# Will this change to a Trainium2 kernel pass its check?

The kernel runs 4 model parts in a row (lintf, samvit, mingru, tinystar) on the 8 cores of one Trainium2 chip. It is written with Tile and Bass and kept as a source tree under src/, which a build step joins into one file. The check builds it, runs it in the instruction-level simulator with the race detector on, and compares the outputs with a reference. The source before the change passes.

## The change

~~~diff
--- a/src/common/stream.py
+++ b/src/common/stream.py
@@ -28,9 +28,6 @@
     def unpark(self, *names):
         for name in names:
             self.issue(self.parked.pop(name))
-    def aside(self, lane, dst, src, ready):
-        lane.after(ready)
-        return self.load([(dst, src)], lane.engine)
     def hold(self, mark):
         if mark is not None:
             self.nc.sync.wait_ge(mark.sem, mark.count)
--- a/src/schedule.py
+++ b/src/schedule.py
@@ -55,28 +55,28 @@
             nc.gpsimd.remote_dma_hostgen_rebase()
             k, mine = l_attend.stage(p)
             states = exchange.gather(p, "states", t("l.states"), t("l.mine").rearrange("p j f -> p (j f)"), mine)
-            p.stream.through("s.wv", after=states.here)
+            p.stream.through("s.wq", after=states.here)
             y = l_mlp.stage(p, l_mix.stage(p, k, states))
             s_attend.ahead(p)
             s_attend.prepare(p)
             warm.spin(p, 0, 4)
             rows = exchange.swap(p, "rows", t("l.pair")[:, 0, :], t("l.pair")[:, 1, :], y)
-            p.stream.through("s.down0", after=rows.here)
+            p.stream.through("s.up2", after=rows.here)
             qk, v = s_attend.stage(p, side, [y, rows.there])
             folds = m_windows.prepare(p)
             mT = s_scores.stage(p, qk, v)
             heads = exchange.swap(p, "heads", t("s.other"), t("s.mT").rearrange("p j r -> p (j r)"), mT)
-            p.stream.through("m.gate0", after=heads.here)
+            p.stream.through("m.wo1", after=heads.here)
             s_mlp.early(p, mT)
             part = s_mlp.stage(p, heads)
             exchange.to_first(p, "y0", [(slots.by_rank(p.gathered["y0"]), t("l.pair")[:, 1, :])], None)
             halves = exchange.scatter(p, "halves", t("s.halves"), t("s.part"), part, "R (m S j) c -> S (R m j) c", m=4, j=4)
-            p.stream.through("m.up0", after=halves.here)
+            p.stream.through("m.gate1", after=halves.here)
             doubled = t_keys.double(p)
             t_keys.turn(p, range(0, 5), (6, 7, 4, 5), doubled)
             piece, y1 = m_windows.stage(p, folds, halves.there)
             pieces = exchange.gather(p, "pieces", t("m.pieces"), t("m.piece").rearrange("p k r -> p (k r)"), piece)
-            p.stream.through("m.down0", after=pieces.here)
+            p.stream.through("m.up1", after=pieces.here)
             ready = ahead(p)
             t_keys.turn(p, range(5, 8), (4, 5, 6, 7), doubled)
             warm.spin(p, 1, 4)
--- a/src/tinystar/attend.py
+++ b/src/tinystar/attend.py
@@ -1,8 +1,9 @@
-from src.common.isa import ALU, FN, X, XY
+from src.common.isa import ALU, FN, XY
 from src.common.turn import bf16
 from src.tinystar import config as C
+from src.tinystar.query import keep_values, new_values
 from src.tinystar.residual import early
-SIZES = (384, 321)
+ODD = 321
 MIX = 3
 def scores(p, g, q, k):
     t, pair = p.t, p.pairs[1 + g]
@@ -11,15 +12,14 @@
         for half in range(2):
             lo = 64 * half
             lane = p.pe.after(q, k, p.bank[2 + 2 * g].free, p.bank[3 + 2 * g].free)
-            last = s == 3 and half == 1
-            m = (lane if last else lane.quiet).matmul(pair[out, half, 0:384], t("t.qq")[lo : lo + 64, b, :], t("t.kT")[lo : lo + 64, b, :, :].rearrange("p i n -> p (i n)"), start=True, stop=True)
-    return m
+            lane.quiet.matmul(pair[out, half, 0:384], t("t.qq")[lo : lo + 64, b, :], t("t.kT")[lo : lo + 64, b, :, :].rearrange("p i n -> p (i n)"), start=True, stop=True)
+    ones = t("ident")[0:1, 0:1].to_broadcast([1, 128])
+    return p.pe.after(p.voids).matmul(pair[:, 1, ODD:384], ones, t("t.void"), start=False, stop=True, skip_group_check=True)
 def highest(p, g, m):
     return p.dve.after(m).tensor_reduce(p.t("t.top")[:, g : g + 1], p.pairs[1 + g][:, :, 0:384], XY, ALU.max, negate=True)
 def raised(p, g, top):
     t, pair = p.t, p.pairs[1 + g]
-    for half, n in enumerate(SIZES):
-        m = p.act.after(top, p.zeros).activation(t("t.pr")[:, g, half, 0:n], pair[:, half, 0:n], FN.Exp, bias=t("t.top")[:, g : g + 1], accum_out=t("t.tot")[:, g, half : half + 1])
+    m = p.act.after(top).activation(t("t.pr")[:, g, :, :], pair[:, :, 0:384], FN.Exp, bias=t("t.top")[:, g : g + 1], accum_out=t("t.tot")[:, g : g + 1])
     p.bank[2 + 2 * g].free = p.bank[3 + 2 * g].free = m
     return m
 def weights(p, g, m):
@@ -31,15 +31,15 @@
         k = (lane if j == 5 else lane.quiet).transpose(dst[:, j, :], t("t.pr")[:, g, j % 2, a : a + 128], t("ident"))
     bank.free = p.dve.after(k).tensor_copy(t("t.prT")[:, g, :, :], dst)
     return bank.free
-def values(p, g, m, v):
+def values(p, g, m, v, blocks):
     t, out = p.t, p.bank[MIX].ap[:, 64 * g : 64 * g + 64]
-    for j in range(6):
+    for j in blocks:
         n = 128 if j < 5 else 65
         for s in range(C.PER_GROUP):
             b, rows = C.PER_GROUP * g + s, slice(C.PAD * s, C.PAD * s + C.PAD)
             lane = p.pe.after(m, p.stream.mark("t.vn"), v if j == 5 else None, p.bank[MIX].free)
-            last = j == 5 and s == 3
-            r = (lane if last else lane.quiet).matmul(out[rows, :], t("t.prT")[:n, g, j, rows], t("t.vn")[:n, b, j, :], start=j == 0, stop=j == 5)
+            last = j == 5 and s == 3 and g == C.GROUPS - 1
+            r = (lane if last else lane.quiet).matmul(out[rows, :], t("t.prT")[:n, g, j, rows], t("t.vn")[:n, b, j, :], start=j == 0, stop=j == 5, skip_group_check=True)
     return r
 def collected(p, m, inv):
     t, bank = p.t, p.bank[0]
@@ -58,14 +58,17 @@
 def stage(p, q, k, v):
     groups = range(C.GROUPS)
     raw = [scores(p, g, q, k) for g in groups]
+    new = new_values(p, v)
     tops = [highest(p, g, raw[g]) for g in groups]
     marks = [raised(p, g, tops[g]) for g in groups]
+    kept = [keep_values(p, part) for part in new]
     by_keys = [weights(p, 0, marks[0])]
     for g in groups:
         if g < 2:
             by_keys.append(weights(p, g + 1, marks[g + 1]))
-        m = values(p, g, by_keys[g], v)
+        values(p, g, by_keys[g], None, range(5))
+    for g in groups:
+        m = values(p, g, None, kept, (5,))
     early(p)
-    d = p.dve.after(marks[-1]).tensor_reduce(p.t("t.inv"), p.t("t.tot"), X, ALU.add)
-    return collected(p, m, p.dve.after(d).reciprocal(p.t("t.inv"), p.t("t.inv")))
+    return collected(p, m, p.dve.after(marks[-1]).reciprocal(p.t("t.inv"), p.t("t.tot")))
 
--- a/src/tinystar/config.py
+++ b/src/tinystar/config.py
@@ -2,6 +2,7 @@
 SCALE = 0.125
 SEQS = 12
 TOTAL = 96
+VOID = -32768.0
 GROUPS, PER_GROUP, PAD = 3, 4, 32
 GAIN_A, BIAS_A, GAIN_M, BIAS_M = range(4)
 TILES_A, TILES_M = 0, 24
--- a/src/tinystar/plan.py
+++ b/src/tinystar/plan.py
@@ -14,6 +14,7 @@
         ("t.rows", (4, 768), BF16),
         ("t.eighth", (2, 768), BF16),
         ("t.pick", (12, 96), F32),
+        ("t.void", (1, 63), BF16),
     ]),
     *pack("w4", 0, (FIRST, A), [
         ("t.kn", (128, 12, 6, 64), BF16),
@@ -39,7 +40,7 @@
         ("t.yT", (128, 6, 12), BF16),
         ("t.vnew", (12, 64), BF16),
         ("t.top", (128, 3), F32),
-        ("t.tot", (128, 3, 2), F32),
+        ("t.tot", (128, 3), F32),
         ("t.inv", (128, 3), F32),
         ("t.mix", (128, 3, 64), BF16),
         ("t.mT", (128, 6, 12), BF16),
--- a/src/tinystar/query.py
+++ b/src/tinystar/query.py
@@ -13,11 +13,12 @@
     p.bias_q = pool.after(m).tensor_scalar(bias, bias, C.SCALE, None, ALU.mult)
     pool.tensor_copy(t("t.swap")[:, 0:64], t("ident")[:, 64:128])
     pool.tensor_copy(t("t.swap")[:, 64:128], t("ident")[:, 0:64])
+    p.voids = pool.memset(t("t.void"), C.VOID)
     pool.after(p.stream.mark("t.pick")).tensor_copy(t("t.sel"), t("t.pick"))
 def prepare(p, free):
     pool, t = p.pool.after(free), p.t
     roots(p)
-    p.zeros = [pool.memset(t("t.qq"), 0.0), pool.memset(t("t.pr")[:, :, 1, 320:384], 0.0)]
+    p.zeros = pool.memset(t("t.qq"), 0.0)
 def affine(p, out, src, tiles, gain, bias, mark):
     four = p.t("t.cols")[:, tiles : tiles + 24].rearrange("p (k v) -> p k v", v=4)
     column = lambda v: four[:, :, v : v + 1].to_broadcast([128, 6, B])
@@ -64,5 +65,20 @@
     steps = rows_by(t("t.hT"), t("t.wv"), slice(0, 64)) + [bias_row(p, t("t.rows"), C.ROW_V, slice(0, 64), B)]
     v = chain(p, vb.ap[:B, 0:64], steps, [hT, vb.free, p.stream.mark("t.wv")])
     vb.free = p.act.after(v).copy(t("t.vnew"), vb.ap[:B, 0:64])
-    return p.stream.aside(p.act, t("t.vn")[64:65, :, 5, :], t("t.vnew"), [vb.free, p.stream.mark("t.vn")])
+    return vb.free
+def new_values(p, v):
+    t, marks = p.t, []
+    for bank, seqs in ((0, range(0, 8)), (1, range(8, B))):
+        for b in seqs:
+            lane = p.pe.after(v, p.bank[bank].free)
+            out = p.bank[bank].ap[64:65, (b % 8) * 64 : (b % 8) * 64 + 64]
+            m = (lane if b == seqs[-1] else lane.quiet).matmul(out, t("ident")[:B, b : b + 1], t("t.vnew"), start=True, stop=True)
+        marks.append((bank, seqs, m))
+    return marks
+def keep_values(p, part):
+    bank, seqs, m = part
+    src = p.bank[bank].ap[64:65, 0 : 64 * len(seqs)].rearrange("p (b e) -> p b e", e=64)
+    dst = p.t("t.vn")[64:65, seqs[0] : seqs[-1] + 1, 5, :]
+    p.bank[bank].free = p.act.after(m, p.stream.mark("t.vn")).copy(dst, src)
+    return p.bank[bank].free
 
~~~

## Review

No result has come yet. The change moves stream loads in src/schedule.py and rewrites the exponentials and the values in src/tinystar/attend.py. What does the schedule before the change do, stage by stage, and where do the through calls stand in it?

~~~text
$ cat -n src/schedule.py | sed -n '1,80p'
1	from contextlib import ExitStack
2	from src.common import consts, exchange, norm, outputs, slots, warm
3	from src.common.isa import ALU
4	from src.common.program import Program
5	from src.lintf import attend as l_attend
6	from src.lintf import loads as l_loads
7	from src.lintf import mix as l_mix
8	from src.lintf import mlp as l_mlp
9	from src.lintf import plan as l_plan
10	from src.mingru import config as m_config
11	from src.mingru import loads as m_loads
12	from src.mingru import mlp as m_mlp
13	from src.mingru import plan as m_plan
14	from src.mingru import scan as m_scan
15	from src.mingru import windows as m_windows
16	from src.samvit import attend as s_attend
17	from src.samvit import loads as s_loads
18	from src.samvit import mlp as s_mlp
19	from src.samvit import plan as s_plan
20	from src.samvit import scores as s_scores
21	from src.tinystar import attend as t_attend
22	from src.tinystar import keys as t_keys
23	from src.tinystar import loads as t_loads
24	from src.tinystar import mlp as t_mlp
25	from src.tinystar import plan as t_plan
26	from src.tinystar import query as t_query
27	from src.tinystar import total as t_total
28	PLAN = [*consts.PLAN, *slots.PLAN, *l_plan.PLAN, *s_plan.PLAN, *m_plan.PLAN, *t_plan.PLAN]
29	def fill(p, core):
30	    s_small, first, second = s_loads.batches(p, core)
31	    m_small, own, gate, up, down = m_loads.batches(p)
32	    t_small, keys, values, t_first, t_late = t_loads.batches(p, core)
33	    for small in (s_small, m_small, t_small):
34	        p.stream.park(small)
35	    for batches in (first, second, own[:3], keys, own[3:], gate, up, down, t_first, values, t_late):
36	        p.stream.add(batches)
37	def ahead(p):
38	    ready = m_scan.ahead(p)
39	    t_query.ahead(p)
40	    p.dve.after(p.stream.mark("t.vec")).tensor_scalar(p.t("t.eighth"), p.t("t.rows")[0:2, :], 0.125, None, ALU.mult)
41	    return ready
42	def run(tc, ins, outs):
43	    with ExitStack() as stack, tc.manual_schedule():
44	        p = Program(tc, ins, outs, PLAN, stack)
45	        t, nc = p.t, p.nc
46	        p.stream.add(l_loads.batches(p))
47	        side = nc.vector.snap(nc.vector.partition_id() // 4)
48	        p.gathered = slots.gathered(p)
49	        with p.section("stack"):
50	            p.stream.through("l.rows2")
51	            core = nc.sync.partition_id()
52	            fill(p, core)
53	            norm.roots(p)
54	            consts.make(p)
55	            nc.gpsimd.remote_dma_hostgen_rebase()
56	            k, mine = l_attend.stage(p)
57	            states = exchange.gather(p, "states", t("l.states"), t("l.mine").rearrange("p j f -> p (j f)"), mine)
58	            p.stream.through("s.wv", after=states.here)
59	            y = l_mlp.stage(p, l_mix.stage(p, k, states))
60	            s_attend.ahead(p)
61	            s_attend.prepare(p)
62	            warm.spin(p, 0, 4)
63	            rows = exchange.swap(p, "rows", t("l.pair")[:, 0, :], t("l.pair")[:, 1, :], y)
64	            p.stream.through("s.down0", after=rows.here)
65	            qk, v = s_attend.stage(p, side, [y, rows.there])
66	            folds = m_windows.prepare(p)
67	            mT = s_scores.stage(p, qk, v)
68	            heads = exchange.swap(p, "heads", t("s.other"), t("s.mT").rearrange("p j r -> p (j r)"), mT)
69	            p.stream.through("m.gate0", after=heads.here)
70	            s_mlp.early(p, mT)
71	            part = s_mlp.stage(p, heads)
72	            exchange.to_first(p, "y0", [(slots.by_rank(p.gathered["y0"]), t("l.pair")[:, 1, :])], None)
73	            halves = exchange.scatter(p, "halves", t("s.halves"), t("s.part"), part, "R (m S j) c -> S (R m j) c", m=4, j=4)
74	            p.stream.through("m.up0", after=halves.here)
75	            doubled = t_keys.double(p)
76	            t_keys.turn(p, range(0, 5), (6, 7, 4, 5), doubled)
77	            piece, y1 = m_windows.stage(p, folds, halves.there)
78	            pieces = exchange.gather(p, "pieces", t("m.pieces"), t("m.piece").rearrange("p k r -> p (k r)"), piece)
79	            p.stream.through("m.down0", after=pieces.here)
80	            ready = ahead(p)
~~~

The lines before show the through calls at 50, 58, 64, 69, 74 and 79 of src/schedule.py. How does src/common/stream.py issue batches, hold on a mark and hand out the semaphores of a load?

~~~text
$ cat -n src/common/stream.py | sed -n '1,60p'
1	from src.common.isa import F32
2	from src.common.lanes import Mark
3	RING = 32
4	IN_FLIGHT = 4_000_000
5	LARGE = 60_000
6	class Batch:
7	    def __init__(self, name, loads, queue="sync"):
8	        self.name, self.loads, self.queue = name, loads, queue
9	class Stream:
10	    def __init__(self, program):
11	        self.nc = program.nc
12	        self.ring = [program.tc.alloc_semaphore(f"load{i}") for i in range(RING)]
13	        self.order, self.issued, self.parked = [], 0, {}
14	        self.begin()
15	    def begin(self):
16	        self.count, self.live, self.done, self.flying = [0] * RING, {}, [], []
17	    def add(self, batches):
18	        self.order += batches
19	    def through(self, name, after=None):
20	        self.hold(after)
21	        while True:
22	            batch = self.order.pop(0)
23	            self.issue(batch)
24	            if batch.name == name:
25	                return
26	    def park(self, batches):
27	        self.parked |= {b.name: b for b in batches}
28	    def unpark(self, *names):
29	        for name in names:
30	            self.issue(self.parked.pop(name))
31	    def aside(self, lane, dst, src, ready):
32	        lane.after(ready)
33	        return self.load([(dst, src)], lane.engine)
34	    def hold(self, mark):
35	        if mark is not None:
36	            self.nc.sync.wait_ge(mark.sem, mark.count)
37	    def issue(self, batch):
38	        large = size_of(batch.loads[0][0]) >= LARGE
39	        groups = [[load] for load in batch.loads] if large else [batch.loads]
40	        self.live[batch.name] = [self.load(group, getattr(self.nc, batch.queue)) for group in groups]
41	    def load(self, loads, engine):
42	        slot = self.issued % RING
43	        self.issued += 1
44	        if self.count[slot]:
45	            engine.wait_ge(self.ring[slot], self.count[slot])
46	        self.count[slot] += 16 * len(loads)
47	        mark = Mark(self.ring[slot], self.count[slot])
48	        if engine is self.nc.sync:
49	            self.make_room(sum(size_of(dst) for dst, _ in loads), mark)
50	        for dst, src in loads:
51	            engine.dma_start(out=dst, in_=src).then_inc(self.ring[slot], 16)
52	        self.done += [(mark, dst) for dst, _ in loads]
53	        return mark
54	    def make_room(self, size, mark):
55	        while self.flying and sum(n for n, _ in self.flying) + size > IN_FLIGHT:
56	            _, oldest = self.flying.pop(0)
57	            self.nc.sync.wait_ge(oldest.sem, oldest.count)
58	        self.flying.append((size, mark))
59	    def mark(self, *names):
60	        return [self.live.get(n) for n in names]
~~~

src/common/stream.py line 60 shows that mark returns a list with None in the place of a batch not yet issued, so a mark taken before the load is issued gives its reader nothing to wait for; hold, at lines 34 to 36, puts its wait on the sync engine alone. Which lines of src name stream, through, unpark, mark, aside, live or done?

~~~text
$ grep -rnE 'stream\.|\baside\b|\.done\b|\.flying|\.live\b' src
src/tinystar/query.py:11:    m = columns(p, t("t.cols"), parts, 3, p.stream.mark("t.vec"), p.act)
src/tinystar/query.py:16:    pool.after(p.stream.mark("t.pick")).tensor_copy(t("t.sel"), t("t.pick"))
src/tinystar/query.py:40:    p.doubled = p.dve.after(p.stream.mark("t.wk")).tensor_copy(t("t.wk")[:, :, 1, :], t("t.wk")[:, :, 0, :])
src/tinystar/query.py:43:        q = chain(p, qb.ap[:, j * B : j * B + B], cols_by(t("t.hT"), t("t.wq"), slice(j * 128, j * 128 + 128)), [hT, p.stream.mark("t.wq")])
src/tinystar/query.py:65:    v = chain(p, vb.ap[:B, 0:64], steps, [hT, vb.free, p.stream.mark("t.wv")])
src/tinystar/query.py:67:    return p.stream.aside(p.act, t("t.vn")[64:65, :, 5, :], t("t.vnew"), [vb.free, p.stream.mark("t.vn")])
src/tinystar/mlp.py:12:    m = turned_product(p, p.bank[1], t("t.wo"), [(k, t("t.mT")[:, k, :]) for k in range(6)], B, 6, [mT, p.stream.mark("t.wo")], onto=True)
src/tinystar/mlp.py:29:    hid = up_gelu(p, t("t.hid"), x, t("t.up"), t("t.cols"), C.BIAS_UP, (0, 1, 2), h2s.there, [p.stream.mark("t.up")] * 3, per_bank=1)
src/tinystar/mlp.py:32:        steps = [(t("t.sel"), t("t.x1")[:, C.COLS[c]]), bias_row(p, t("t.eighth"), C.ROW_DOWN, C.COLS[c], C.TOTAL)] + [(t("t.hid")[:, j, :], t("t.down")[:, j, C.COLS[c]], hid[j], p.stream.mark("t.down")) for j in range(3)]
src/tinystar/attend.py:40:            lane = p.pe.after(m, p.stream.mark("t.vn"), v if j == 5 else None, p.bank[MIX].free)
src/tinystar/keys.py:8:            lane = p.pe.after(ready, p.stream.mark("t.kn"), bank.free)
src/tinystar/keys.py:15:    return p.dve.after(p.stream.mark("t.kn")).tensor_copy(t("t.kn")[64:128, :, 5, :], t("t.kn")[0:64, :, 5, :])
src/samvit/mlp.py:18:        chain(p, out, steps, [p.bank[2].free, p.bank[3].free, p.stream.mark("s.own")], part="first")
src/samvit/mlp.py:23:        x1 = chain(p, out, [(other[:, k, :], t("s.far")[:, k, C.COLS[c]]) for k in range(3)], [heads.there, p.stream.mark("s.far")], part="next")
src/samvit/mlp.py:45:    p.stream.unpark("m.vec", "t.vec")
src/samvit/mlp.py:49:    hid = up_gelu(p, t("s.hid"), t("s.h2T"), t("s.up"), t("s.cols"), C.BIAS_UP, (0, 1, 6, 7), h2, [p.stream.mark("s.up0", "s.up1", "s.up2")] * 3)
src/samvit/mlp.py:53:        steps += [(t("s.hid")[:, j, :], t("s.down")[:, j, C.COLS[c]], hid[j], p.stream.mark(f"s.down{j // 6}")) for j in range(12)]
src/samvit/attend.py:13:    columns(p, p.t("s.cols"), parts, 1, p.stream.mark("s.vec"), p.act)
src/samvit/attend.py:17:    p.dve.after(p.stream.mark("s.rows")).tensor_scalar(t("s.half")[:2, :], t("s.rows")[:2, :], 0.5, None, ALU.mult)
src/samvit/attend.py:21:    chain(p, bank.ap[:, 0:384], steps, [bank.free, p.stream.mark("s.hank")], part="first")
src/samvit/attend.py:46:        q = chain(p, qb.ap[:, 0:128], cols_by(t("s.hT"), t("s.wq"), s), [hT, p.stream.mark("s.wq"), qb.free])
src/samvit/attend.py:48:        k = chain(p, kb.ap[:, 0:128], cols_by(t("s.hT"), t("s.wk"), s), [p.stream.mark("s.wk"), kb.free])
src/samvit/attend.py:51:    v = chain(p, vb.ap[:, 0:384], rows_by(t("s.hT"), t("s.wv"), slice(0, 384)) + [bias_row(p, t("s.rows"), C.ROW_V, slice(0, 384), 128)], [p.stream.mark("s.wv", "s.rows"), vb.free])
src/schedule.py:34:        p.stream.park(small)
src/schedule.py:36:        p.stream.add(batches)
src/schedule.py:40:    p.dve.after(p.stream.mark("t.vec")).tensor_scalar(p.t("t.eighth"), p.t("t.rows")[0:2, :], 0.125, None, ALU.mult)
src/schedule.py:46:        p.stream.add(l_loads.batches(p))
src/schedule.py:50:            p.stream.through("l.rows2")
src/schedule.py:58:            p.stream.through("s.wv", after=states.here)
src/schedule.py:64:            p.stream.through("s.down0", after=rows.here)
src/schedule.py:69:            p.stream.through("m.gate0", after=heads.here)
src/schedule.py:74:            p.stream.through("m.up0", after=halves.here)
src/schedule.py:79:            p.stream.through("m.down0", after=pieces.here)
src/schedule.py:86:            p.stream.through("t.vn", after=trail.here)
src/common/stream.py:16:        self.count, self.live, self.done, self.flying = [0] * RING, {}, [], []
src/common/stream.py:31:    def aside(self, lane, dst, src, ready):
src/common/stream.py:40:        self.live[batch.name] = [self.load(group, getattr(self.nc, batch.queue)) for group in groups]
src/common/stream.py:52:        self.done += [(mark, dst) for dst, _ in loads]
src/common/stream.py:55:        while self.flying and sum(n for n, _ in self.flying) + size > IN_FLIGHT:
src/common/stream.py:56:            _, oldest = self.flying.pop(0)
(64 lines in all)
~~~

The order of the batches decides which loads now move across a hold, and src/schedule.py lines 30 to 36 take them from loads modules. Hazard one: a load that moves before a different hold may overwrite live memory or follow its reader's mark. In what order does src/samvit/loads.py list s.wq, s.wk, s.wv, s.own, s.far, s.up and s.down?

~~~text
$ cat -n src/samvit/loads.py | sed -n '1,40p'
1	from concourse import bass
2	from src.common.stream import Batch
3	from src.common.vectors import pieces, tall_loads, tiled, wide_loads
4	from src.samvit import config as C
5	def batches(p, core):
6	    i, t = (lambda n: p.ins["samvit_" + n]), p.t
7	    w = lambda name, src: Batch("s." + name, list(zip((t("s." + name)[:, 0:4, :], t("s." + name)[:, 4:6, :]), tiled(i(src), joined=True))))
8	    half = core // 4
9	    halves = i("w_o").rearrange("(a k p) n -> a p k n", a=2, p=128)
10	    pick = lambda a: halves[bass.ds(a, 1), :, :, :].rearrange("a p k n -> (a p) k n")
11	    up, down = tiled(i("w_up")), tiled(i("w_down"))
12	    small = [
13	        Batch("s.vec", wide_loads([i(n) for n in C.WIDE], t("s.wide")) + tall_loads([i(n) for n in C.TALL], t("s.tall")) + wide_loads([i("b_up")], t("s.bias")), "scalar"),
14	        Batch("s.rows", wide_loads([i(n) for n in C.ROWS], t("s.rows")), "scalar"),
15	    ]
16	    first = [
17	        Batch("s.hank", [(t("s.hank"), bass.AP(i("pos_bias").tensor, 384, [[1, 32], [1023, 6], [1, 224]]))]),
18	        w("wq", "w_q"),
19	        w("wk", "w_k"),
20	        w("wv", "w_v"),
21	        Batch("s.own", [(t("s.own"), pick(half))]),
22	        Batch("s.far", [(t("s.far"), pick(1 - half))]),
23	        *[Batch(f"s.up{c}", pieces(t("s.up"), up, 2 * c, 2 * c + 2, 1)) for c in range(3)],
24	    ]
25	    return small, first, [
26	        *[Batch(f"s.down{c}", pieces(t("s.down"), down, 6 * c, 6 * c + 6, 2)) for c in range(2)],
27	    ]
~~~

All loads of the change get a later hold, since through now stops earlier at each place the change touches. Hazards: marks taken too early, PSUM group starts in bank 3, PE writes in banks 0 and 1. What do the banks and the waits of the query stage look like?

~~~text
$ cat -n src/tinystar/query.py | sed -n '1,70p'
1	from src.common.isa import ALU, FN
2	from src.common.mm import bias_col, bias_row, chain, cols_by, rows_by
3	from src.common.norm import centred, roots, statistics
4	from src.common.turn import bf16
5	from src.common.vectors import JOINED, REPEATED, SIX, columns, hidden
6	from src.tinystar import config as C
7	B = C.SEQS
8	def ahead(p):
9	    t, pool = p.t, p.pool
10	    parts = [(t("t.wide"), JOINED), (t("t.wide"), SIX), (t("t.tall"), [slice(0, 128)]), (t("t.bias"), hidden(3))]
11	    m = columns(p, t("t.cols"), parts, 3, p.stream.mark("t.vec"), p.act)
12	    bias = t("t.cols")[:, C.BIAS_Q : C.BIAS_Q + 6]
13	    p.bias_q = pool.after(m).tensor_scalar(bias, bias, C.SCALE, None, ALU.mult)
14	    pool.tensor_copy(t("t.swap")[:, 0:64], t("ident")[:, 64:128])
15	    pool.tensor_copy(t("t.swap")[:, 64:128], t("ident")[:, 0:64])
16	    pool.after(p.stream.mark("t.pick")).tensor_copy(t("t.sel"), t("t.pick"))
17	def prepare(p, free):
18	    pool, t = p.pool.after(free), p.t
19	    roots(p)
20	    p.zeros = [pool.memset(t("t.qq"), 0.0), pool.memset(t("t.pr")[:, :, 1, 320:384], 0.0)]
21	def affine(p, out, src, tiles, gain, bias, mark):
22	    four = p.t("t.cols")[:, tiles : tiles + 24].rearrange("p (k v) -> p k v", v=4)
23	    column = lambda v: four[:, :, v : v + 1].to_broadcast([128, 6, B])
24	    m = p.dve.after(mark).tensor_tensor(p.t("t.hf"), src, column(gain), ALU.mult)
25	    return p.dve.after(m).tensor_tensor(out, p.t("t.hf"), column(bias), ALU.add)
26	def turned(p, xn, tiles, bank, mark):
27	    dst = bf16(p.bank[bank])[:, 0 : 6 * B]
28	    for n, s in enumerate(tiles):
29	        lane = p.pe.after(mark, p.bank[bank].free)
30	        m = (lane if n == 5 else lane.quiet).transpose(dst[:, n * B : n * B + B], xn[:, s], p.t("ident")[:B, :B])
31	    return m, dst.rearrange("p (k r) -> p k r", k=6)
32	def stage(p, y2):
33	    t, cols = p.t, p.t("t.cols")
34	    x = t("m.y2")[:B, :]
35	    root = statistics(p, x, C.CHUNKS, t("stat"), t("mean"), t("root")[:, 0:1], C.EPS, y2)
36	    xn = centred(p, t("t.xn")[:, 0:512], x, t("mean"), t("root")[:, 0:1], root)
37	    m, src = turned(p, t("t.xn")[:, 0:512], REPEATED, 0, xn)
38	    hT = affine(p, t("t.hT"), src, C.TILES_A, C.GAIN_A, C.BIAS_A, m)
39	    p.bank[0].free = hT
40	    p.doubled = p.dve.after(p.stream.mark("t.wk")).tensor_copy(t("t.wk")[:, :, 1, :], t("t.wk")[:, :, 0, :])
41	    q, qb = None, p.bank[1]
42	    for j in range(6):
43	        q = chain(p, qb.ap[:, j * B : j * B + B], cols_by(t("t.hT"), t("t.wq"), slice(j * 128, j * 128 + 128)), [hT, p.stream.mark("t.wq")])
44	    out = qb.ap[:, 0 : 6 * B].rearrange("p (k r) -> p k r", k=6)
45	    bias = cols[:, C.BIAS_Q : C.BIAS_Q + 6].rearrange("p (k a) -> p k a", a=1).to_broadcast([128, 6, B])
46	    q = p.dve.after(q, p.bias_q).scalar_tensor_tensor(t("t.qT"), out, C.SCALE, bias, ALU.mult, ALU.add)
47	    s = chain(p, p.bank[0].ap[:, 0 : 6 * B], [(t("t.swap"), t("t.qT").rearrange("p k r -> p (k r)"))], [q, p.bank[0].free])
48	    swapped = p.bank[0].ap[:, 0 : 6 * B].rearrange("p (k r) -> p k r", k=6)
49	    marks = []
50	    for lo, even, odd in ((0, t("t.qT"), swapped), (64, swapped, t("t.qT"))):
51	        for first, src in ((0, even), (6, odd)):
52	            dst, part = t("t.qq")[lo : lo + 64, :, first : first + 6], src[lo : lo + 64, :, :].rearrange("p k r -> p r k")
53	            marks.append(p.act.after(s, p.zeros).copy(dst, part) if src is swapped else p.dve.after(s, p.zeros).tensor_copy(dst, part))
54	    p.bank[0].free = marks
55	    return marks, new_key(p, hT), new_rows(p, hT)
56	def new_key(p, hT):
57	    t, kb = p.t, p.bank[2]
58	    wk = t("t.wk").rearrange("p k a e -> p k (a e)")
59	    k = chain(p, kb.ap[:, 0:B], cols_by(t("t.hT"), wk, slice(0, 128)) + [bias_col(p, t("t.rows"), C.ROW_K, slice(0, 128), B)], [hT, p.doubled])
60	    kb.free = p.act.after(k).copy(t("t.kT")[64:128, :, 2, 64], kb.ap[64:128, 0:B])
61	    return kb.free
62	def new_rows(p, hT):
63	    t, vb = p.t, p.bank[3]
64	    steps = rows_by(t("t.hT"), t("t.wv"), slice(0, 64)) + [bias_row(p, t("t.rows"), C.ROW_V, slice(0, 64), B)]
65	    v = chain(p, vb.ap[:B, 0:64], steps, [hT, vb.free, p.stream.mark("t.wv")])
66	    vb.free = p.act.after(v).copy(t("t.vnew"), vb.ap[:B, 0:64])
67	    return p.stream.aside(p.act, t("t.vn")[64:65, :, 5, :], t("t.vnew"), [vb.free, p.stream.mark("t.vn")])
~~~

The hazards named before need the waits of the attend stage before the change. Which banks do weights, collected and early use in src/tinystar/attend.py, and which marks free them?

~~~text
$ cat -n src/tinystar/attend.py | sed -n '1,75p'
1	from src.common.isa import ALU, FN, X, XY
2	from src.common.turn import bf16
3	from src.tinystar import config as C
4	from src.tinystar.residual import early
5	SIZES = (384, 321)
6	MIX = 3
7	def scores(p, g, q, k):
8	    t, pair = p.t, p.pairs[1 + g]
9	    for s in range(C.PER_GROUP):
10	        b, out = C.PER_GROUP * g + s, slice(C.PAD * s, C.PAD * s + C.PAD)
11	        for half in range(2):
12	            lo = 64 * half
13	            lane = p.pe.after(q, k, p.bank[2 + 2 * g].free, p.bank[3 + 2 * g].free)
14	            last = s == 3 and half == 1
15	            m = (lane if last else lane.quiet).matmul(pair[out, half, 0:384], t("t.qq")[lo : lo + 64, b, :], t("t.kT")[lo : lo + 64, b, :, :].rearrange("p i n -> p (i n)"), start=True, stop=True)
16	    return m
17	def highest(p, g, m):
18	    return p.dve.after(m).tensor_reduce(p.t("t.top")[:, g : g + 1], p.pairs[1 + g][:, :, 0:384], XY, ALU.max, negate=True)
19	def raised(p, g, top):
20	    t, pair = p.t, p.pairs[1 + g]
21	    for half, n in enumerate(SIZES):
22	        m = p.act.after(top, p.zeros).activation(t("t.pr")[:, g, half, 0:n], pair[:, half, 0:n], FN.Exp, bias=t("t.top")[:, g : g + 1], accum_out=t("t.tot")[:, g, half : half + 1])
23	    p.bank[2 + 2 * g].free = p.bank[3 + 2 * g].free = m
24	    return m
25	def weights(p, g, m):
26	    t, bank = p.t, p.bank[2 + 2 * g]
27	    dst = bf16(bank)[:, 0:768].rearrange("p (j r) -> p j r", j=6)
28	    for j in range(6):
29	        lane = p.pe.after(m, bank.free)
30	        a = (j // 2) * 128
31	        k = (lane if j == 5 else lane.quiet).transpose(dst[:, j, :], t("t.pr")[:, g, j % 2, a : a + 128], t("ident"))
32	    bank.free = p.dve.after(k).tensor_copy(t("t.prT")[:, g, :, :], dst)
33	    return bank.free
34	def values(p, g, m, v):
35	    t, out = p.t, p.bank[MIX].ap[:, 64 * g : 64 * g + 64]
36	    for j in range(6):
37	        n = 128 if j < 5 else 65
38	        for s in range(C.PER_GROUP):
39	            b, rows = C.PER_GROUP * g + s, slice(C.PAD * s, C.PAD * s + C.PAD)
40	            lane = p.pe.after(m, p.stream.mark("t.vn"), v if j == 5 else None, p.bank[MIX].free)
41	            last = j == 5 and s == 3
42	            r = (lane if last else lane.quiet).matmul(out[rows, :], t("t.prT")[:n, g, j, rows], t("t.vn")[:n, b, j, :], start=j == 0, stop=j == 5)
43	    return r
44	def collected(p, m, inv):
45	    t, bank = p.t, p.bank[0]
46	    src = p.bank[MIX].ap[:, 0:192].rearrange("p (g e) -> p g e", g=3)
47	    d = p.dve.after(m, inv).tensor_tensor(t("t.mix"), src, t("t.inv").rearrange("p (g a) -> p g a", a=1).to_broadcast([128, 3, 64]), ALU.mult)
48	    p.bank[MIX].free = d
49	    dst = bf16(bank)[0:64, 0:384]
50	    for g in range(C.GROUPS):
51	        lane = p.pe.after(d, bank.free)
52	        k = (lane if g == 2 else lane.quiet).transpose(dst[:, 128 * g : 128 * g + 128], t("t.mix")[:, g, :], t("ident"))
53	    by_seq = dst.rearrange("p (b r) -> p b r", r=C.PAD)
54	    for par in range(2):
55	        d = p.dve.after(k).tensor_copy(t("t.mT")[64 * par : 64 * par + 64, :, :], by_seq[:, :, 6 * par : 6 * par + 6].rearrange("p b j -> p j b"))
56	    bank.free = d
57	    return d
58	def stage(p, q, k, v):
59	    groups = range(C.GROUPS)
60	    raw = [scores(p, g, q, k) for g in groups]
61	    tops = [highest(p, g, raw[g]) for g in groups]
62	    marks = [raised(p, g, tops[g]) for g in groups]
63	    by_keys = [weights(p, 0, marks[0])]
64	    for g in groups:
65	        if g < 2:
66	            by_keys.append(weights(p, g + 1, marks[g + 1]))
67	        m = values(p, g, by_keys[g], v)
68	    early(p)
69	    d = p.dve.after(marks[-1]).tensor_reduce(p.t("t.inv"), p.t("t.tot"), X, ALU.add)
70	    return collected(p, m, p.dve.after(d).reciprocal(p.t("t.inv"), p.t("t.inv")))
~~~

The hazard of the interleaved groups in bank 3 turns on what start does to the rest of a PSUM bank. Which pages of docs describe start, stop, accumulation groups and the zeroing region?

~~~text
$ grep -rnE 'start=|accumulat|zero region|has_written|pending' docs
(library or docs, not printed)
~~~

Lines 153 to 159 of docs/trainium-docs/engines/06-advanced-details.md say that a start clears the written bits, not the data, of a whole bank in the quadrants written, and src/tinystar/attend.py puts three groups in bank MIX. The same lines point for detail to the PSUM page of the memories folder. What does that page say of a start, of bits in other columns of the bank and of a later matmul without start?

~~~text
$ grep -rnE 'has_written|zero region|quadrant|start=True' docs/trainium-docs/memories/02-psum.md
(library or docs, not printed)
~~~

The first grep of stream uses was cut at 40 lines of 64, so the readers of the m. batches did not print. Which lines of src/mingru take marks or call through?

~~~text
$ grep -rnE 'stream\.|def early|def stage|def ahead|def prepare' src/mingru
src/mingru/windows.py:8:def prepare(p):
src/mingru/windows.py:13:def stage(p, folds, halves):
src/mingru/windows.py:22:    xn = p.dve.after(y, s, p.stream.mark("m.vec")).scalar_tensor_tensor(t("m.xn"), t("m.y1")[:, 0:512], root, t("m.ga"), ALU.mult, ALU.mult)
src/mingru/mlp.py:14:def early(p):
src/mingru/mlp.py:22:def stage(p, trail):
src/mingru/mlp.py:25:    x1 = onto(p, turned_product(p, p.bank[2], t("m.wo"), steps, rows, 4, [trail.there, p.stream.mark("m.wo0", "m.wo1")]), 2)
src/mingru/mlp.py:33:    p.stream.through("t.down", after=h2)
src/mingru/mlp.py:39:                m = chain(p, p.bank[b].ap[:, n * rows : n * rows + rows], [(w[:, k, j * 128 : j * 128 + 128], t("m.h2T")[:, k, :]) for k in range(4)], [h2, p.stream.mark("m.gate0", "m.gate1", "m.up0", "m.up1"), p.bank[b].free])
src/mingru/mlp.py:44:    steps = [(t("m.hid")[:, j, :], t("m.down")[:, j, :], hid[j // 4], p.stream.mark(f"m.down{j // 4}")) for j in range(12)]
src/mingru/scan.py:5:def ahead(p):
src/mingru/scan.py:7:    m = columns(p, t("m.cols")[:, 0:2], [(t("m.vec"), [slice(0, 128)])], 2, p.stream.mark("m.vec"), p.act)
src/mingru/scan.py:9:def stage(p, pieces, columns_ready):
src/mingru/scan.py:14:    mf, mu, my = chain(p, f, over(t("m.wf")), [pieces.there, p.stream.mark("m.wf", "m.wu", "m.wy"), [p.bank[b].free for b in (4, 5, 6)]]), chain(p, u, over(t("m.wu"))), chain(p, y, over(t("m.wy")))
~~~

The grep of the PSUM page pointed to lines 156, 166 and 173 of docs/trainium-docs/memories/02-psum.md: a second start in one bank and quadrant clears the bits of the first group, and the simulator copies this. src/mingru/mlp.py line 39 reads after its loads. Which faults does the page say still raise with the check skipped?

~~~text
$ cat -n docs/trainium-docs/memories/02-psum.md | sed -n '154,176p'
(library or docs, not printed)
~~~

PSUM banks 0 and 1 gain writers in new_values, and early runs after the values. Which banks does src/tinystar/residual.py write in early, and on which marks does it wait?

~~~text
$ cat -n src/tinystar/residual.py | sed -n '1,50p'
1	from src.common.mm import bias_col
2	from src.tinystar import config as C
3	B = C.SEQS
4	PAIR, TURNED = 2, 1
5	TILES = [slice(j * 128, j * 128 + 128) for j in (0, 1, 2, 3, 0, 1)]
6	def banks(p, rows):
7	    return [p.pairs[PAIR][:rows, 0, :], p.pairs[PAIR][:rows, 1, 0:256]]
8	def early(p):
9	    t, bank = p.t, p.bank[TURNED]
10	    for j, cols in enumerate(TILES):
11	        out = bank.ap[:, j * B : (j + 1) * B]
12	        bias = bias_col(p, t("t.rows"), C.ROW_O, slice(j * 128, j * 128 + 128), B)
13	        for a, b in ((t("m.y2")[:B, cols], t("ident")[:B, :B]), bias):
14	            lane = p.pe.after(bank.free)
15	            start = j == 0 and b is not bias[1]
16	            m = (lane if j == 5 and b is bias[1] else lane.quiet).matmul(out, a, b, start=start, stop=True, skip_group_check=True)
17	    return m
~~~

By line 156 of the PSUM page, a second start in the same bank and quadrant while a group is open there makes that group's next matmul without start overwrite its partial sum; src/tinystar/residual.py line 15 sets start just once for bank 1. Line 173 says that, with the check skipped, the comparison shows such a fault. How large is the attention term against the residual in reference.py?

~~~text
$ cat -n reference.py | sed -n '1,80p'
1	"""4 layers in a row; each one after the first takes a block of the output before it, and every output is returned.
2	1. Linear Transformer on 1024 positions.
3	2. One SAM ViT-B windowed layer on 512 positions.
4	3. minGRU-style block on 320 positions.
5	4. One Tiny-StarCoder layer, one new token for each of 96 sequences with a cache of 704.
6	"""
7	import jax
8	import jax.numpy as jnp
9	
10	kernel_name = "stack_lintf_samvit_mingru_tinystar"
11	
12	
13	def _draw(key, shape, scale, shift):
14	    return (shift + scale * jax.random.normal(key, shape, jnp.float32)).astype(jnp.bfloat16)
15	
16	
17	def setup_inputs():
18	    ks = jax.random.split(jax.random.key(0), 71)
19	    return {
20	        "lintf_x": _draw(ks[0], (1024, 512), 1.0, 0.0),
21	        "lintf_g_a": _draw(ks[1], (512,), 0.1, 1.0),
22	        "lintf_b_a": _draw(ks[2], (512,), 0.1, 0.0),
23	        "lintf_w_q": _draw(ks[3], (512, 512), 0.044194, 0.0),
24	        "lintf_b_q": _draw(ks[4], (512,), 0.1, 0.0),
25	        "lintf_w_k": _draw(ks[5], (512, 512), 0.044194, 0.0),
26	        "lintf_b_k": _draw(ks[6], (512,), 0.1, 0.0),
27	        "lintf_w_v": _draw(ks[7], (512, 512), 0.044194, 0.0),
28	        "lintf_b_v": _draw(ks[8], (512,), 0.1, 0.0),
29	        "lintf_w_o": _draw(ks[9], (512, 512), 0.265165, 0.0),
30	        "lintf_b_o": _draw(ks[10], (512,), 0.1, 0.0),
31	        "lintf_g_m": _draw(ks[11], (512,), 0.1, 1.0),
32	        "lintf_b_m": _draw(ks[12], (512,), 0.1, 0.0),
33	        "lintf_w_mup": _draw(ks[13], (512, 2048), 0.044194, 0.0),
34	        "lintf_b_mup": _draw(ks[14], (2048,), 0.1, 0.0),
35	        "lintf_w_mdown": _draw(ks[15], (2048, 512), 0.022097, 0.0),
36	        "lintf_b_mdown": _draw(ks[16], (512,), 0.1, 0.0),
37	        "samvit_g_a": _draw(ks[19], (768,), 0.1, 1.0),
38	        "samvit_b_a": _draw(ks[20], (768,), 0.1, 0.0),
39	        "samvit_w_q": _draw(ks[21], (768, 768), 0.04691, 0.0),
40	        "samvit_b_q": _draw(ks[22], (768,), 0.1, 0.0),
41	        "samvit_w_k": _draw(ks[23], (768, 768), 0.04691, 0.0),
42	        "samvit_b_k": _draw(ks[24], (768,), 0.1, 0.0),
43	        "samvit_w_v": _draw(ks[25], (768, 768), 0.036084, 0.0),
44	        "samvit_b_v": _draw(ks[26], (768,), 0.1, 0.0),
45	        "samvit_pos_bias": _draw(ks[27], (12, 1023), 1.0, 0.0),
46	        "samvit_w_o": _draw(ks[28], (768, 768), 0.072169, 0.0),
47	        "samvit_b_o": _draw(ks[29], (768,), 0.1, 0.0),
48	        "samvit_g_m": _draw(ks[30], (768,), 0.1, 1.0),
49	        "samvit_b_m": _draw(ks[31], (768,), 0.1, 0.0),
50	        "samvit_w_up": _draw(ks[32], (768, 3072), 0.036084, 0.0),
51	        "samvit_b_up": _draw(ks[33], (3072,), 0.1, 0.0),
52	        "samvit_w_down": _draw(ks[34], (3072, 768), 0.018042, 0.0),
53	        "samvit_b_down": _draw(ks[35], (768,), 0.1, 0.0),
54	        "mingru_g_a": _draw(ks[38], (512,), 0.1, 1.0),
55	        "mingru_w_y": _draw(ks[39], (512, 1024), 0.044194, 0.0),
56	        "mingru_w_u": _draw(ks[40], (512, 1024), 0.044194, 0.0),
57	        "mingru_b_u": _draw(ks[41], (1024,), 0.1, 0.0),
58	        "mingru_w_f": _draw(ks[42], (512, 1024), 0.044194, 0.0),
59	        "mingru_b_f": _draw(ks[43], (1024,), 0.1, 0.0),
60	        "mingru_w_o": _draw(ks[44], (1024, 512), 0.0625, 0.0),
61	        "mingru_b_o": _draw(ks[45], (512,), 0.1, 0.0),
62	        "mingru_g_m": _draw(ks[46], (512,), 0.1, 1.0),
63	        "mingru_w_mgate": _draw(ks[47], (512, 1536), 0.044194, 0.0),
64	        "mingru_w_mup": _draw(ks[48], (512, 1536), 0.044194, 0.0),
65	        "mingru_w_mdown": _draw(ks[49], (1536, 512), 0.025516, 0.0),
66	        "tinystar_g_a": _draw(ks[52], (768,), 0.1, 1.0),
67	        "tinystar_b_a": _draw(ks[53], (768,), 0.1, 0.0),
68	        "tinystar_w_q": _draw(ks[54], (768, 768), 0.04691, 0.0),
69	        "tinystar_b_q": _draw(ks[55], (768,), 0.1, 0.0),
70	        "tinystar_w_k": _draw(ks[56], (768, 64), 0.04691, 0.0),
71	        "tinystar_b_k": _draw(ks[57], (64,), 0.1, 0.0),
72	        "tinystar_w_v": _draw(ks[58], (768, 64), 0.036084, 0.0),
73	        "tinystar_b_v": _draw(ks[59], (64,), 0.1, 0.0),
74	        "tinystar_k_past": _draw(ks[60], (96, 1, 704, 64), 1.3, 0.0),
75	        "tinystar_v_past": _draw(ks[61], (96, 1, 704, 64), 1.0, 0.0),
76	        "tinystar_w_o": _draw(ks[62], (768, 768), 0.072169, 0.0),
77	        "tinystar_b_o": _draw(ks[63], (768,), 0.1, 0.0),
78	        "tinystar_g_m": _draw(ks[64], (768,), 0.1, 1.0),
79	        "tinystar_b_m": _draw(ks[65], (768,), 0.1, 0.0),
80	        "tinystar_w_up": _draw(ks[66], (768, 3072), 0.036084, 0.0),
~~~

reference.py lines 74 to 76 draw the cached keys at 1.3, the values at 1.0 and w_o at 0.072169, so the attention term is likely not small. The tolerance was not shown. Does the check report wrong values?

## Verdict

1. The change stops through earlier, masks with t.void, writes the new values by PE and ACT, and splits values into blocks 0 to 4 of every group, then block 5.
2. Stream: the printed marks for s.wk, s.wv, s.down, m.gate, m.up and m.down still follow their loads (samvit/attend.py 46-51, samvit/mlp.py 53, mingru/mlp.py 33-44). Loads only come later, so they overwrite nothing sooner.
3. New values: bank 0 waits for its readers; bank 1's DVE reader is waited for by PE at query.py 47. kept orders ACT before block 5, and the bank marks it sets order early.
4. Void addition: each quadrant of the half-1 bank was written by its own start before it, so -32768 adds.
5. The heaviest risk: bank 3 holds the three groups in columns 64g to 64g+63, on the same quadrants. Previously each group finished before the next start. Now the starts of groups 1 and 2 clear the bits of the earlier columns (02-psum.md 156, 166), so block 5 of groups 0 and 1 overwrites the sums of blocks 0 to 4. skip_group_check silences the error. Eight of 12 sequences lose 640 of 705 keys.
6. Open: the tolerance, and whether accum_out spans two free dimensions.

Forecast: wrong values.

## The check

~~~text
tile_stack_lintf_samvit_mingru_tinystar.py: 46 modules, 1614 lines
Relative error of output 0 in the simulator: 2.729e-03
Relative error of output 1 in the simulator: 4.136e-03
Relative error of output 2 in the simulator: 5.176e-03
Relative error of output 3 in the simulator: 8.643e-02
E   AssertionError: relative error 8.643116e-02 > 2e-2 in output 3
E   assert 0.08643116362639904 < 0.02
1 failed
~~~

## Finding the cause

Yes: the check reports wrong values, in output 3, with 8.643e-02 against a limit of 2e-2, while outputs 0 to 2 stay at or below 5.176e-03. The shape of accum_out raised no message. Does output 3 return below the limit when, in bank MIX, just group 0 keeps a start?

The message names output 3, the output of tinystar, with relative error 8.643e-02. In values of src/tinystar/attend.py, out takes columns 64g to 64g+63 of bank MIX (3), and each of the three groups sets start at j == 0. The change calls values for blocks 0 to 4 of groups 0, 1 and 2 first and for block 5 afterwards. A start clears the written bits of the whole bank in its quadrant, so the starts of groups 1 and 2 clear the bits of the groups before them. Block 5 of groups 0 and 1 then overwrites the sums of blocks 0 to 4, while group 2 keeps its own. The split of the loop set this off, and skip_group_check=True kept the simulator's group check silent.

~~~diff
--- a/src/tinystar/attend.py
+++ b/src/tinystar/attend.py
@@ -39,7 +39,7 @@
             b, rows = C.PER_GROUP * g + s, slice(C.PAD * s, C.PAD * s + C.PAD)
             lane = p.pe.after(m, p.stream.mark("t.vn"), v if j == 5 else None, p.bank[MIX].free)
             last = j == 5 and s == 3 and g == C.GROUPS - 1
-            r = (lane if last else lane.quiet).matmul(out[rows, :], t("t.prT")[:n, g, j, rows], t("t.vn")[:n, b, j, :], start=j == 0, stop=j == 5, skip_group_check=True)
+            r = (lane if last else lane.quiet).matmul(out[rows, :], t("t.prT")[:n, g, j, rows], t("t.vn")[:n, b, j, :], start=g == 0 and j == 0, stop=j == 5, skip_group_check=True)
     return r
 def collected(p, m, inv):
     t, bank = p.t, p.bank[0]
~~~

The kernel likely passes. The four starts of group 0 clear bank 3 in all four quadrants; block 0 of groups 1 and 2 then finds its bits clear and overwrites, and later blocks, including block 5, add. The error of output 3 likely falls below 2e-2, and outputs 0 to 2 likely stay as they are.

~~~text
tile_stack_lintf_samvit_mingru_tinystar.py: 46 modules, 1614 lines
Relative error of output 0 in the simulator: 2.729e-03
Relative error of output 1 in the simulator: 4.136e-03
Relative error of output 2 in the simulator: 5.176e-03
Relative error of output 3 in the simulator: 6.231e-03
1 passed
~~~

## Why

In values of src/tinystar/attend.py, three groups sum into separate columns of bank MIX, on the same four 32-row quadrants. The change ran blocks 0 to 4 of every group before any block 5, yet kept start at j == 0 per group, with skip_group_check=True. As docs/trainium-docs/memories/02-psum.md states for trn2, start=True clears the written bits of the whole bank in the quadrants the matmul writes, and a start=False matmul overwrites where the bit is clear. So block 5 of groups 0 and 1 replaced their earlier sums. Output 3 had error 8.643e-02; giving start to group 0's block 0 alone, the one edit, brought 6.231e-03 and a pass. In these runs output 3 failed when another group's start fell between a group's first and last blocks in bank MIX, and held when none did.

Read before the verdict: src/schedule.py:1-80, src/common/stream.py:1-60, src/samvit/loads.py:1-40, src/tinystar/query.py:1-70, src/tinystar/attend.py:1-75, docs/trainium-docs/memories/02-psum.md:154-176, src/tinystar/residual.py:1-50, reference.py:1-80.
